# Will this change to a Trainium2 kernel pass its check?

The kernel runs 3 model parts in a row (siglip, confl, internlm) on the 8 cores of one Trainium2 chip. It is written with Tile and Bass and kept as a source tree under src/, which a build step joins into one file. The check builds it, runs it in the instruction-level simulator with the race detector on, and compares the outputs with a reference. The source before the change passes.

## The change

~~~diff
--- a/src/common/attention.py
+++ b/src/common/attention.py
@@ -24,18 +24,18 @@
     v.drain()
     v.tensor_scalar(P, P, sm[:, 2:3], None, ALU.mult).then_inc(s.at_p, 1)
 def turn(nc, a, s, n, i):
-    t, P, ps = nc.tensor, a["P"][:, i % 3, :], a.b16(5 + i % 2, 512)
+    t, P, ps = nc.tensor, a["P"][:, i % 3, :], a.f32(5 + i % 2)
     t.wait_ge(s.at_p, n + i + 1)
     if n + i > 1:
         t.wait_ge(s.at_c, n + i - 1)
     for c in range(4):
-        x = t.transpose(ps[:, c * 128 : c * 128 + 128], P[:, c * 128 : c * 128 + 128], a["ident"][:, :])
+        x = t.matmul(ps[:, c * 128 : c * 128 + 128], P[:, c * 128 : c * 128 + 128], a["ident"][:, :], start=True, stop=True, skip_group_check=True)
     x.then_inc(s.at_t, 1)
 def keep(nc, a, s, n, i):
     nc.scalar.wait_ge(s.at_t, n + i + 1)
     if n + i > 1:
         nc.scalar.wait_ge(s.at_v, n + i - 1)
-    nc.scalar.copy(a["PT"][:, i % 2, :], a.b16(5 + i % 2, 512)).then_inc(s.at_c, 1)
+    nc.scalar.copy(a["PT"][:, i % 2, :], a.f32(5 + i % 2)).then_inc(s.at_c, 1)
 def region(a, i, dh, rows):
     lo = rows * (i % 2)
     return a.bank[PV[i // 4][i % 2]][lo : lo + dh, 0:256]
--- a/src/common/consts.py
+++ b/src/common/consts.py
@@ -7,8 +7,6 @@
     p.memset(ident[:, :], 1.0)
     p.drain()
     p.affine_select(ident[:, :], ident[:, :], [[-1, 128]], ALU.is_equal, 0.0, base=0, channel_multiplier=1).then_inc(s.con_pool, 1)
-    v.memset(a["rowS"][:, :], 0.0).then_inc(s.con_rows, 1)
-    v.memset(a["rowC"][:, :], 0.0).then_inc(s.con_rows, 1)
     for i, value in enumerate((0.0, 1e-06, 0.0, 1e-05)):
         v.memset(a["eps"][:, i : i + 1], value)
     v.memset(sel[:, :, :], 0.0)
--- a/src/common/plan.py
+++ b/src/common/plan.py
@@ -14,7 +14,7 @@
 def tables():
     yield chain(0, 2176, ("ident", [128, 128], BF), ("sel", [128, 2, 32], BF), ("gsum", [128, 128], F), ("selg", [4, 128], BF), ("perm", [128, 128], BF),
                 ("fold", [128, 32], F), ("ident32", [128, 128], F), ("eps", [128, 4], F))
-    yield chain(2176, 11072, ("colS", [128, 48], BF), ("colC", [128, 96], BF), ("rowS", [128, 128], BF), ("rowC", [128, 128], BF), ("vecS", [128, 64], F), ("vecC", [128, 128], F),
+    yield chain(2176, 11072, ("colS", [128, 18], BF), ("vecS", [128, 64], F), ("vecC", [128, 128], F),
                 ("brow", [4, 8, 288], BF), ("gout", [128, 2, 256], F), ("qkvb", [128, 6], F))
     yield chain(11072, 22528, ("xown", [128, 2, 288], F), ("xn0", [128, 288], BF), ("xn1", [128, 288], BF), ("tmp0", [128, 288], F), ("tmp1", [128, 288], F),
                 ("xt0", [128, 288], BF), ("xt1", [128, 288], BF), ("hsend0", [128, 288], BF), ("hsend1", [128, 288], BF), ("st", [128, 2, 6], F),
@@ -39,4 +39,6 @@
                 ("cw_pw1", [128, 2, 8, 128], BF), ("cw_pw2", [128, 1, 1024], BF), ("cw_f2up", [128, 8, 512], BF), ("cw_f2down", [128, 4, 1024], BF))
     yield chain(128480, 144864, ("iw_qkv", [128, 16, 512], BF))
     yield chain(175584, SLAB, ("kTc", [128, 128, 128], BF), ("ics", [128, 2, 64], BF))
+    yield chain(175584, SLAB, ("rowC", [1, 14336], BF))
+    yield chain(144864, 175584, ("rowS", [1, 5632], BF))
 
--- a/src/common/sems.py
+++ b/src/common/sems.py
@@ -1,6 +1,6 @@
 LOCAL = """up_pe up_act dn_pe dn_act dn_dve
 at_s at_m at_e at_p at_t at_c at_v at_x
-con_pool con_dve con_rows fin fin1 fin2 res_in vec_in2 n1_dve n1_pe n1_evd n1_act qk_pe qk_dve qk_act v_pe v_act v_dve res_pe res_act
+con_pool con_dve col_act fin fin1 fin2 res_in vec_in2 n1_dve n1_pe n1_evd n1_act qk_pe qk_dve qk_act v_pe v_act v_dve res_pe res_act
 vec_in cst_dve cst_pool vec_pe vec_dve rot_pe rot_dve rot_act tab_pe tab_dve
 glu_pe glu_act glu_dve cv_pe cv_dve cv_tr cv_act
 sent kt_pe kt_act il_pe il_dve il_act fold_dve il_fold fold_pe fold_w hand_pe y_dve""".split()
--- a/src/common/vectors.py
+++ b/src/common/vectors.py
@@ -3,32 +3,34 @@
 ALU = mybir.AluOpType
 class Vectors:
     def __init__(self):
-        self.width, self.nrows, self.col, self.loads, self.rows = 0, 0, {}, [], {}
-    def columns(self, name, ap, parts=128):
-        k = ap.shape[0] // parts
-        self.col[name] = self.width
-        self.loads.append((False, slice(0, parts), slice(self.width, self.width + k), ap.rearrange("(p k) -> p k", p=parts)))
-        self.width += k
-    def row(self, name, ap):
-        n, w = ap.shape
-        self.rows[name] = self.nrows
-        self.loads.append((True, slice(self.nrows, self.nrows + n), slice(0, w), ap))
-        self.nrows += n
-    def close(self):
-        self.col |= {n: self.width + r for n, r in self.rows.items()}
-def load(eng, vec, cols, rows, sem):
-    for turned, p, f, ap in vec.loads:
-        eng.dma_start(out=(rows if turned else cols)[p, f], in_=ap).then_inc(sem, 16)
-def finish(nc, a, vec, cols, rows, out, bank, loaded, pe, dve, gains=()):
-    v, ps, n, w = nc.vector, a.b16(bank, 128), vec.nrows, vec.width
-    nc.tensor.wait_ge(*loaded)
-    nc.tensor.transpose(ps[:, 0:n], rows[0:n, :], a["ident"][0:n, 0:n]).then_inc(pe[0], 1)
-    v.wait_ge(*loaded)
-    v.tensor_copy(out[:, 0:w], cols[:, 0:w])
-    v.wait_ge(pe[0], pe[1] + 1)
-    x = v.tensor_copy(out[:, w : w + n], ps[:, 0:n])
+        self.n, self.w, self.col, self.loads, self.cuts = 0, 0, {}, [], []
+    def add(self, name, ap, k=1, blocks=1):
+        n = ap.shape[0]
+        self.col[name] = self.w
+        self.loads.append((self.n, n, ap))
+        for b in range(blocks):
+            m = n // blocks
+            for c in range(k):
+                self.cuts.append((self.w, self.n + b * m + c, m // k, k))
+                self.w += 1
+        self.n += n
+def load(eng, vec, row, sem):
+    for lo, n, ap in vec.loads:
+        eng.dma_start(out=row[:, lo : lo + n], in_=ap.rearrange("(r n) -> r n", r=1)).then_inc(sem, 16)
+def columns(nc, a, vec, row, bank, loaded, sem, part=slice(None)):
+    t, one = nc.tensor, a["ident"][0:1, 0:1]
+    if not part.start:
+        t.matmul(a.f32(bank, vec.w), a["ident"][:, :], a["sel"][:, 0, 16:17].broadcast_to([128, vec.w]), start=True, stop=True, skip_group_check=True)
+    t.wait_ge(*loaded)
+    for w, lo, n, k in vec.cuts[part]:
+        x = t.matmul(a.f32(bank)[0:n, w : w + 1], row[:, lo : lo + (n - 1) * k + 1 : k], one, start=True, stop=True, skip_group_check=True)
+    x.then_inc(sem, 1)
+def keep(nc, a, vec, bank, out, ready, sem, gains=()):
+    v = nc.vector
+    v.wait_ge(*ready)
+    x = v.tensor_copy(out[:, 0 : vec.w], a.f32(bank, vec.w))
     v.drain()
     for lo, hi in gains:
         x = v.tensor_scalar(out[:, lo:hi], out[:, lo:hi], FACTOR, None, ALU.mult)
-    x.then_inc(dve[0], 1)
+    x.then_inc(sem, 1)
 
--- a/src/confl/plan.py
+++ b/src/confl/plan.py
@@ -4,13 +4,15 @@
 GAINS = ("g_f1", "g_a", "g_c", "g_f2")
 def vectors(vec, ins, pid):
     g = lambda n: ins[f"confl_{n}"]
-    for n in GAINS + ("b_f1", "b_a", "b_c", "b_f2", "b_f1up", "b_f2up"):
-        vec.columns(n, g(n))
+    for n in GAINS + ("b_f1", "b_a", "b_c", "b_f2"):
+        vec.add(n, g(n), 8)
+    for n in ("b_f1up", "b_f2up"):
+        vec.add(n, g(n), 4)
     for n in ("b_q", "b_k", "b_v", "g_dw", "b_dw"):
-        vec.row(n, g(n).rearrange("(h e) -> h e", h=1))
+        vec.add(n, g(n))
     for i, n in enumerate(("b_u", "b_gate")):
-        vec.row(n, g("b_pw1")[bass.ds(pid * 128 + 1024 * i, 128)].rearrange("(h e) -> h e", h=1))
-    vec.row("taps", g("taps"))
+        vec.add(n, g("b_pw1")[bass.ds(pid * 128 + 1024 * i, 128)])
+    vec.add("taps", g("taps").rearrange("j c -> (j c)"), 1, 15)
 def rows(w, k):
     return w.rearrange("(p c) n -> p c n", c=k)
 def load(nc, a, stream, ins, pid):
@@ -23,7 +25,7 @@
         put(WQ + i, a["cw_qkv"][:, i, :, :], rows(g(f"w_{n}"), 8))
     put(WO, a["cw_o"][:, :, :], rows(g("w_o"), 1))
     for i, n in enumerate(("cos", "sin")):
-        put(COS + i, a["cs"][:, i, :, :], g(n).rearrange("(t p) e -> p t e", p=128))
+        put(COS + i, a["cs"][:, i, :, :], g(n).rearrange("(p t) e -> p t e", t=4))
     row("b_f1down")
     row("b_o")
     for i in range(2):
--- a/src/confl/tables.py
+++ b/src/confl/tables.py
@@ -31,8 +31,8 @@
         x = t.matmul(a.f32(4)[:, i * 256 : i * 256 + 256], a["selg"][:, :], a["brow"][:, 6 + i, 0:256], start=True, stop=True, skip_group_check=True)
     x.then_inc(s.tab_pe, 1)
     v.wait_ge(s.tab_pe, 2)
-    v.tensor_copy(a["cosT"][:, :], a.b16(7)[:, 0:512])
-    v.tensor_copy(a["sinT"][:, :], a.b16(7)[:, 512:1024])
+    for i, dst in enumerate((a["cosT"], a["sinT"])):
+        v.tensor_copy(dst[:, :].rearrange("e (p t) -> e t p", t=4), a.b16(7)[:, 512 * i : 512 * i + 512].rearrange("e (t p) -> e t p", t=4))
     v.tensor_scalar(a["gout"][:, 0, :], a.f32(4, 256), FACTOR, None, ALU.mult)
     v.tensor_copy(a["gout"][:, 1, :], a.f32(4)[:, 256:512]).then_inc(s.tab_dve, 1)
 
--- a/src/internlm/keys.py
+++ b/src/internlm/keys.py
@@ -7,9 +7,9 @@
         ps, n = a.b16(banks[i]), 2 * c + i
         if n > 1:
             t.wait_ge(s.kt_act, n - 1)
-        for b in range(GROUP):
-            x = t.transpose(ps[:, b * 128 : b * 128 + 128], a["kTc"][:, GROUP * n + b, :], a["ident"][:, :])
+        for i_s in range(GROUP):
+            x = t.transpose(ps[:, i_s * 128 : i_s * 128 + 128], a["kTc"][:, GROUP * n + i_s, :], a["ident"][:, :])
         x.then_inc(s.kt_pe, 1)
         nc.scalar.wait_ge(s.kt_pe, n + 1)
-        nc.scalar.copy(a["kTc"][:, GROUP * n : GROUP * n + GROUP, :].rearrange("p b s -> p (b s)"), ps).then_inc(s.kt_act, 1)
+        nc.scalar.copy(a["kTc"][:, GROUP * n : GROUP * n + GROUP, :].rearrange("p s b -> p (s b)"), ps).then_inc(s.kt_act, 1)
 
--- a/src/internlm/plan.py
+++ b/src/internlm/plan.py
@@ -1,14 +1,13 @@
 KEYS = 32
-VALS = KEYS + 8
-W = VALS + 2
-VALS2 = W + 6
-WO, ICOS, ISIN = range(VALS2 + 2, VALS2 + 5)
+W = KEYS + 8
+VALS = W + 6
+WO, ICOS, ISIN = range(W + 8, W + 11)
+VALS2 = W + 11
 KB, VB = 16, 32
 def vectors(vec, ins):
-    for i in range(2):
-        vec.columns(f"ilm_g{i}", ins["internlm_g_a"][1024 * i : 1024 * i + 1024])
+    vec.add("ilm_g", ins["internlm_g_a"], 8, 2)
 def keys(nc, a, stream, ins):
-    src = ins["internlm_k_past"].rearrange("b k s e -> s (b k) e")
+    src = ins["internlm_k_past"].rearrange("b k s e -> b (k s) e")
     for c in range(8):
         stream.load(nc.sync, KEYS + c, a["kTc"][:, KB * c : KB * c + KB, :], src[:, KB * c : KB * c + KB, :])
 def values(nc, a, stream, ins, part):
--- a/src/internlm/scores.py
+++ b/src/internlm/scores.py
@@ -9,7 +9,7 @@
     t.wait_ge(s.il_dve, 4)
     t.wait_ge(s.kt_act, 16)
     for b in range(B):
-        x = t.matmul(out[:, b, :], a["kTc"][:, b, :], a["qI"][:, b, :], start=b == 0, stop=b == B - 1, skip_group_check=True)
+        x = t.matmul(out[:, b, :], a["kTc"][:, :, b], a["qI"][:, b, :], start=b == 0, stop=b == B - 1, skip_group_check=True)
     x.then_inc(s.il_pe, 1)
     nc.scalar.wait_ge(s.il_pe, 4)
     nc.scalar.copy(a["sT"][:, :], ps).then_inc(s.il_act, 1)
--- a/src/schedule.py
+++ b/src/schedule.py
@@ -19,55 +19,56 @@
 LATER = "y2 mixI y1_0 hI it1 it2 rot vN snew qb qI sT im isum iP iPb idiag iPT".split()
 def prologue(nc, a, s, stream, ins, vs, vc):
     splan.vectors(vs, ins)
+    vectors.load(nc.gpsimd, vs, a["rowS"], s.vec_in)
     splan.load(nc, a, stream, ins)
-    nc.scalar.wait_ge(s.con_rows, 1)
-    vectors.load(nc.scalar, vs, a["colS"], a["rowS"], s.vec_in)
     consts.make(nc, a, s)
     pid = nc.sync.partition_id()
     entry.residual_load(nc, a, s, ins, pid)
     splan.load_rest(nc, a, stream, ins)
     cplan.vectors(vc, ins, pid)
     iplan.vectors(vc, ins)
-    vc.close()
+    vectors.load(nc.sync, vc, a["rowC"], s.vec_in2)
+    nc.sync.wait_ge(s.vec_dve, 1)
     cplan.load(nc, a, stream, ins, pid)
-    nc.sync.wait_ge(s.con_rows, 2)
-    vectors.load(nc.sync, vc, a["colC"], a["rowC"], s.vec_in2)
+    nc.sync.wait_ge(s.vec_pe, 3)
     iplan.keys(nc, a, stream, ins)
     nc.tensor.wait_ge(s.con_dve, 1)
-    warm(nc, a, 20, 4)
+    vectors.columns(nc, a, vs, a["rowS"], 7, (s.vec_in, 16 * len(vs.loads)), s.vec_pe, slice(0, 18))
+    nc.scalar.wait_ge(s.vec_pe, 1)
+    nc.scalar.copy(a["colS"][:, :], a.f32(7, 18)).then_inc(s.col_act, 1)
+    nc.tensor.wait_ge(s.col_act, 1)
+    vectors.columns(nc, a, vs, a["rowS"], 7, (s.vec_in, 16 * len(vs.loads)), s.vec_pe, slice(18, None))
+    vectors.columns(nc, a, vc, a["rowC"], 3, (s.vec_in2, 16 * len(vc.loads)), s.vec_pe)
 def later_loads(nc, a, s, stream, ins):
-    nc.sync.wait_ge(s.v_pe, 4)
-    iplan.values(nc, a, stream, ins, 0)
     nc.sync.wait_ge(s.gat[1], 48)
     iplan.weights(nc, a, stream, ins)
+    iplan.values(nc, a, stream, ins, 0)
+    iplan.last(nc, a, stream, ins)
+    nc.sync.wait_ge(s.gat[1], 96)
     iplan.values(nc, a, stream, ins, 1)
-    iplan.last(nc, a, stream, ins)
 def blocks(nc, a, s, stream, vs, vc, full):
     S, C = (lambda n: a["vecS"][:, vs.col[n] :]), (lambda n: a["vecC"][:, vc.col[n] :])
     C1 = lambda n: C(n)[:, 0:1]
-    raw = lambda n: a["colS"][:, vs.col[n] : vs.col[n] + 9]
     key = lambda c: keys.chunk(nc, a, s, stream, c, (4, 7))
     got = lambda h, k, row, factor: chain.collect(nc, a, s, h, k, cplan.ROW[row][1], factor, stream.at(cplan.ROW[row][0]))
     take = lambda h: chain.handover(nc, a, s, h, 1, 288, stream.at(splan.BD))
     go = lambda h, k, n: chain.settle(nc, a, s, h, k, C(f"g_{n}"), C(f"b_{n}"))
-    loaded, g = (s.vec_in, 16 * len(vs.loads)), vs.col["g_m"]
+    g = vs.col["g_m"]
+    gains = [(vc.col[n], vc.col[n] + w) for n, w in (("g_f1", 32), ("ilm_g", 16), ("g_dw", 1))]
     def finish():
-        vectors.finish(nc, a, vs, a["colS"], a["rowS"], a["vecS"], 7, loaded, (s.vec_pe, 0), (s.vec_dve, 0), ((g, g + 9),))
-        nc.scalar.wait_ge(s.vec_dve, 1)
-        nc.vector.wait_ge(s.vec_dve, 1)
-        nc.tensor.wait_ge(s.vec_dve, 1)
-    siglip.start(nc, a, s, stream, loaded, raw("b_a"), raw("g_a"), S("b_q"), finish)
+        vectors.keep(nc, a, vs, 7, a["vecS"], (s.vec_pe, 2), s.vec_dve, ((g, g + 9),))
+        vectors.keep(nc, a, vc, 3, a["vecC"], (s.vec_pe, 3), s.vec_dve, gains)
+        nc.scalar.wait_ge(s.vec_dve, 2)
+        nc.tensor.wait_ge(s.vec_dve, 2)
+    siglip.start(nc, a, s, stream, S("b_q"), finish)
     siglip.mixes(nc, a, s, stream, S("g_m"), S("b_m"))
     nc.tensor.wait_ge(s.at_x, 4)
     key(0)
     up_bias = a["vecS"][:, vs.col["b_up"] : vs.col["b_up"] + 4], S("b_up_t")
     siglip.up(nc, a, s, stream, 0, up_bias)
-    gains = [(vc.col[n], vc.col[n] + 8) for n in cplan.GAINS + ("ilm_g0", "ilm_g1")] + [(vc.col["g_dw"], vc.col["g_dw"] + 1)]
     nc.tensor.wait_ge(s.kt_act, 2)
-    vectors.finish(nc, a, vc, a["colC"], a["rowC"], a["vecC"], 4, (s.vec_in2, 16 * len(vc.loads)), (s.vec_pe, 1), (s.vec_dve, 1), gains)
     tables.expand(nc, a, s, stream, C("taps"))
     siglip.down(nc, a, s, stream, 0)
-    nc.tensor.wait_ge(s.vec_dve, 2)
     tables.turn(nc, a, s, stream)
     siglip.up(nc, a, s, stream, 1, up_bias)
     take(0)
@@ -100,9 +101,9 @@
     for h in range(2):
         conv.glu(nc, a, s, stream, h, 4, C1)
     nc.tensor.wait_ge(s.kt_act, 6)
-    iqkv.fold(nc, a, s, stream, C("ilm_g0"), 0)
+    iqkv.fold(nc, a, s, stream, C("ilm_g"), 0)
     conv.taps(nc, a, s)
-    iqkv.fold(nc, a, s, stream, C("ilm_g1"), 1)
+    iqkv.fold(nc, a, s, stream, C("ilm_g")[:, 8:], 1)
     warm(nc, a, 20, 2)
     conv.norm(nc, a, s, C1)
     for h in range(2):
--- a/src/siglip/layer.py
+++ b/src/siglip/layer.py
@@ -3,17 +3,15 @@
 from src.siglip import entry, plan, qkv
 from src.siglip.config import D, DH, FF, K, W
 ACT = mybir.ActivationFunctionType
-def start(nc, a, s, stream, loaded, bias, gain, rows, finish):
-    nc.tensor.wait_ge(*loaded)
-    qkv.fold(nc, a, s, stream, bias)
+def start(nc, a, s, stream, rows, finish):
+    qkv.fold(nc, a, s, stream)
     entry.residual(nc, a, s)
     for pair in range(2):
         for j in range(2):
             entry.statistics(nc, a, 2 * pair + j, stream.at(plan.X0 + 2 * pair + j))
         entry.normalize(nc, a, s, pair)
         if pair == 0:
-            nc.vector.wait_ge(*loaded)
-            qkv.scale(nc, a, s, gain)
+            qkv.scale(nc, a, s)
         for j in range(2):
             entry.turn(nc, a, s, 2 * pair + j)
             entry.keep(nc, a, s, 2 * pair + j)
--- a/src/siglip/plan.py
+++ b/src/siglip/plan.py
@@ -1,14 +1,13 @@
-from src.siglip.config import DH, QKV
+from src.siglip.config import DH
 X0, X1, X2, X3, WQ, WK, WV, WO, UP, DOWN, DOWN_T, BO, BD = range(13)
 def vectors(vec, ins):
     g = lambda n: ins[f"siglip_{n}"]
-    for n in ("g_a", "b_a", "g_m", "b_m"):
-        vec.columns(n, g(n))
-    vec.columns("b_up", g("b_up")[0:512])
+    for n in ("b_a", "g_a", "g_m", "b_m"):
+        vec.add(n, g(n), 9)
     for n in ("b_q", "b_k", "b_v"):
-        vec.row(n, g(n).rearrange("(h e) -> h e", e=DH))
-    vec.row("b_up_t", g("b_up")[512:538].rearrange("(h e) -> h e", h=1))
-    vec.close()
+        vec.add(n, g(n), 1, 2)
+    vec.add("b_up", g("b_up")[0:512], 4)
+    vec.add("b_up_t", g("b_up")[512:538])
 def rows(w, k):
     return w.rearrange("(p c) n -> p c n", c=k)
 def load(nc, a, stream, ins):
@@ -16,8 +15,8 @@
     x = g("x").rearrange("(t p) n -> p t n", p=128)
     for t, eng in enumerate((nc.sync, nc.scalar, nc.sync, nc.scalar)):
         stream.load(eng, X0 + t, a["xnat"][:, t, :], x[:, t, :])
-    for i, n in enumerate(("w_q", "w_k", "w_v")):
-        stream.load(nc.sync, WQ + i, a["sw_qkv"][:, i, :, :], rows(g(n), 9))
+    for i, (n, eng) in enumerate((("w_q", nc.sync), ("w_k", nc.scalar), ("w_v", nc.sync))):
+        stream.load(eng, WQ + i, a["sw_qkv"][:, i, :, :], rows(g(n), 9))
 def load_rest(nc, a, stream, ins):
     g = lambda n: ins[f"siglip_{n}"]
     put = lambda i, out, in_: stream.load(nc.sync, i, out, in_)
--- a/src/siglip/qkv.py
+++ b/src/siglip/qkv.py
@@ -4,8 +4,9 @@
 ALU = mybir.AluOpType
 ACT = mybir.ActivationFunctionType
 BANKS = (4, 7, 5, 6)
-def fold(nc, a, s, stream, bias):
-    t, w, ps = nc.tensor, a["sw_qkv"], a.f32(4, 6)
+def fold(nc, a, s, stream):
+    t, w, ps, bias = nc.tensor, a["sw_qkv"], a.f32(4, 6), a["colS"][:, 0:9]
+    t.wait_ge(s.col_act, 1)
     for i in range(3):
         t.wait_ge(*stream.at(plan.WQ + i))
         for hd in range(HEADS):
@@ -13,8 +14,9 @@
             for c in range(K):
                 x = t.matmul(out, w[:, i, c, hd * DH : hd * DH + DH], bias[:, c : c + 1], start=c == 0, stop=c == K - 1, skip_group_check=True)
         x.then_inc(s.fold_pe, 1)
-def scale(nc, a, s, gain):
-    w = a["sw_qkv"]
+def scale(nc, a, s):
+    w, gain = a["sw_qkv"], a["colS"][:, 9:18]
+    nc.vector.wait_ge(s.col_act, 1)
     for i in range(3):
         nc.vector.wait_ge(s.fold_pe, i + 1)
         nc.vector.tensor_tensor(w[:, i, :, :], w[:, i, :, :], gain.unsqueeze(2).broadcast_to([128, K, QKV]), ALU.mult).then_inc(s.fold_w, 1)
~~~

## Review

The change moves the bias and gain vectors into single-row tiles rowS and rowC and turns them by matrix products. Where does the memory plan place those rows, and which other tiles share their byte ranges?

~~~text
$ cat -n src/common/plan.py | sed -n '1,60p'
1	from concourse import mybir
2	BF, F = mybir.dt.bfloat16, mybir.dt.float32
3	SLAB = 208896
4	def chain(o, end, *items):
5	    out = {}
6	    for name, shape, dtype in items:
7	        n = 4 if dtype == F else 2
8	        for s in shape[1:]:
9	            n *= s
10	        out[name] = (o, shape, dtype)
11	        o += -(-n // 32) * 32
12	    assert o <= end, (items[0][0], o, end)
13	    return out
14	def tables():
15	    yield chain(0, 2176, ("ident", [128, 128], BF), ("sel", [128, 2, 32], BF), ("gsum", [128, 128], F), ("selg", [4, 128], BF), ("perm", [128, 128], BF),
16	                ("fold", [128, 32], F), ("ident32", [128, 128], F), ("eps", [128, 4], F))
17	    yield chain(2176, 11072, ("colS", [128, 48], BF), ("colC", [128, 96], BF), ("rowS", [128, 128], BF), ("rowC", [128, 128], BF), ("vecS", [128, 64], F), ("vecC", [128, 128], F),
18	                ("brow", [4, 8, 288], BF), ("gout", [128, 2, 256], F), ("qkvb", [128, 6], F))
19	    yield chain(11072, 22528, ("xown", [128, 2, 288], F), ("xn0", [128, 288], BF), ("xn1", [128, 288], BF), ("tmp0", [128, 288], F), ("tmp1", [128, 288], F),
20	                ("xt0", [128, 288], BF), ("xt1", [128, 288], BF), ("hsend0", [128, 288], BF), ("hsend1", [128, 288], BF), ("st", [128, 2, 6], F),
21	                ("mv", [128, 2, 2], F), ("tot", [128, 2, 4], F), ("nw", [128, 2, 2, 4], F), ("y0_0", [128, 288], BF), ("y0_1", [128, 288], BF), ("y1_0", [128, 256], BF), ("y1_1", [128, 256], BF), ("y2", [128, 256], BF))
22	    yield chain(22528, 55296, ("hall0", [128, 8, 288], BF), ("hall1", [128, 8, 288], BF), ("part0", [128, 2, 1152], BF), ("part1", [128, 2, 1152], BF),
23	                ("recv0", [128, 2, 1152], BF), ("recv1", [128, 2, 1152], BF), ("hid0", [128, 5, 256], BF), ("hid1", [128, 5, 256], BF))
24	    yield chain(22528, 50176, ("h1", [128, 9, 512], BF), ("xnat", [128, 4, 1152], BF), ("xn1_0", [128, 1152], BF), ("xn1_1", [128, 1152], BF),
25	                ("st1", [128, 4, 3, 6], F), ("mv1", [128, 4, 2], F), ("nx1", [128, 2, 2], F), ("nw1", [128, 2, 2, 2], F), ("x64", [64, 1152], BF))
26	    yield chain(55296, 67776, ("qT", [128, 2, 512], BF), ("kT", [128, 2, 512], BF), ("V", [128, 4, 144], BF), ("P", [128, 3, 512], BF),
27	                ("PT", [128, 2, 512], BF), ("mixT", [128, 2, 512], BF), ("sm", [128, 4, 4], F))
28	    yield chain(67776, 86272, ("cs", [128, 2, 4, 32], BF), ("cexp", [128, 8, 128], BF), ("cosT", [128, 512], BF), ("sinT", [128, 512], BF), ("swap", [128, 128], BF),
29	                ("diag", [128, 15, 128], BF), ("uT", [128, 526], BF), ("qraw", [128, 512], BF), ("kraw", [128, 512], BF), ("vraw", [128, 2, 256], BF), ("rt", [128, 2, 256], F),
30	                ("sig", [128, 2, 256], F), ("cst", [128, 4, 6], F), ("cmv", [128, 4, 2], F), ("csq", [128, 2, 4], F), ("ctot", [128, 2, 4], F), ("cstall", [128, 8, 8], F), ("cn", [128, 4, 128], BF))
31	    yield chain(67776, 86272, ("hI", [128, 8, 128], BF), ("it1", [128, 384], F), ("it2", [128, 384], F), ("rot", [128, 384], F), ("vN", [128, 128], BF),
32	                ("snew", [128, 2], F), ("qb", [128, 256], BF), ("qI", [128, 128, 2], BF), ("sT", [128, 256], F), ("im", [128, 4], F), ("isum", [128, 8], F),
33	                ("iP", [128, 2, 128], F), ("iPb", [128, 2, 128], BF), ("idiag", [128, 2, 128], BF), ("iPT", [128, 128, 2], BF), ("mixI", [128, 256], BF))
34	    yield chain(94880, 128480, ("sw_qkv", [128, 3, 9, 144], BF), ("sw_o", [72, 2, 1152], BF), ("sw_up", [128, 9, 538], BF), ("sw_down", [128, 5, 1152], BF))
35	    yield chain(86272, 102656, ("vC0", [128, 64, 128], BF))
36	    yield chain(102656, 110848, ("iw_o", [128, 2, 2048], BF))
37	    yield chain(112096, 128480, ("vC1", [128, 64, 128], BF))
38	    yield chain(128480, 175584, ("cw_f1up", [128, 8, 512], BF), ("cw_f1down", [128, 4, 1024], BF), ("cw_qkv", [128, 3, 8, 128], BF), ("cw_o", [128, 1, 1024], BF),
39	                ("cw_pw1", [128, 2, 8, 128], BF), ("cw_pw2", [128, 1, 1024], BF), ("cw_f2up", [128, 8, 512], BF), ("cw_f2down", [128, 4, 1024], BF))
40	    yield chain(128480, 144864, ("iw_qkv", [128, 16, 512], BF))
41	    yield chain(175584, SLAB, ("kTc", [128, 128, 128], BF), ("ics", [128, 2, 64], BF))
~~~

The plan places rowC at 175584, the base of kTc, and rowS at 144864, the base of cw_qkv since cw_f1up and cw_f1down take 8192 bytes each from 128480. In what order do the prologue and blocks issue the loads, waits and uses before the change?

~~~text
$ cat -n src/schedule.py | sed -n '1,80p'
1	from concourse import mybir
2	from src.common import consts, outputs, plan, vectors
3	from src.common.arena import Arena
4	from src.common.sems import Sems
5	from src.common.stream import Stream
6	from src.common.warm import warm
7	from src.confl import attn, chain, conv, ff, tables
8	from src.confl import plan as cplan
9	from src.confl import qkv as cqkv
10	from src.internlm import keys, mix, scores, spread
11	from src.internlm import plan as iplan
12	from src.internlm import qkv as iqkv
13	from src.siglip import entry
14	from src.siglip import layer as siglip
15	from src.siglip import plan as splan
16	BF = mybir.dt.bfloat16
17	TAIL = "hI it1 it2 rot vN snew qb qI sT im isum iP iPb idiag iPT hall1 ident ident32 ics iw_qkv kTc xown recv0 sel selg brow st mv tot nw gout gsum eps y1_0 y1_1"
18	LAST = "vN idiag iPT vC0 vC1 mixI iw_o part0 recv0 perm y1_1 sel y2"
19	LATER = "y2 mixI y1_0 hI it1 it2 rot vN snew qb qI sT im isum iP iPb idiag iPT".split()
20	def prologue(nc, a, s, stream, ins, vs, vc):
21	    splan.vectors(vs, ins)
22	    splan.load(nc, a, stream, ins)
23	    nc.scalar.wait_ge(s.con_rows, 1)
24	    vectors.load(nc.scalar, vs, a["colS"], a["rowS"], s.vec_in)
25	    consts.make(nc, a, s)
26	    pid = nc.sync.partition_id()
27	    entry.residual_load(nc, a, s, ins, pid)
28	    splan.load_rest(nc, a, stream, ins)
29	    cplan.vectors(vc, ins, pid)
30	    iplan.vectors(vc, ins)
31	    vc.close()
32	    cplan.load(nc, a, stream, ins, pid)
33	    nc.sync.wait_ge(s.con_rows, 2)
34	    vectors.load(nc.sync, vc, a["colC"], a["rowC"], s.vec_in2)
35	    iplan.keys(nc, a, stream, ins)
36	    nc.tensor.wait_ge(s.con_dve, 1)
37	    warm(nc, a, 20, 4)
38	def later_loads(nc, a, s, stream, ins):
39	    nc.sync.wait_ge(s.v_pe, 4)
40	    iplan.values(nc, a, stream, ins, 0)
41	    nc.sync.wait_ge(s.gat[1], 48)
42	    iplan.weights(nc, a, stream, ins)
43	    iplan.values(nc, a, stream, ins, 1)
44	    iplan.last(nc, a, stream, ins)
45	def blocks(nc, a, s, stream, vs, vc, full):
46	    S, C = (lambda n: a["vecS"][:, vs.col[n] :]), (lambda n: a["vecC"][:, vc.col[n] :])
47	    C1 = lambda n: C(n)[:, 0:1]
48	    raw = lambda n: a["colS"][:, vs.col[n] : vs.col[n] + 9]
49	    key = lambda c: keys.chunk(nc, a, s, stream, c, (4, 7))
50	    got = lambda h, k, row, factor: chain.collect(nc, a, s, h, k, cplan.ROW[row][1], factor, stream.at(cplan.ROW[row][0]))
51	    take = lambda h: chain.handover(nc, a, s, h, 1, 288, stream.at(splan.BD))
52	    go = lambda h, k, n: chain.settle(nc, a, s, h, k, C(f"g_{n}"), C(f"b_{n}"))
53	    loaded, g = (s.vec_in, 16 * len(vs.loads)), vs.col["g_m"]
54	    def finish():
55	        vectors.finish(nc, a, vs, a["colS"], a["rowS"], a["vecS"], 7, loaded, (s.vec_pe, 0), (s.vec_dve, 0), ((g, g + 9),))
56	        nc.scalar.wait_ge(s.vec_dve, 1)
57	        nc.vector.wait_ge(s.vec_dve, 1)
58	        nc.tensor.wait_ge(s.vec_dve, 1)
59	    siglip.start(nc, a, s, stream, loaded, raw("b_a"), raw("g_a"), S("b_q"), finish)
60	    siglip.mixes(nc, a, s, stream, S("g_m"), S("b_m"))
61	    nc.tensor.wait_ge(s.at_x, 4)
62	    key(0)
63	    up_bias = a["vecS"][:, vs.col["b_up"] : vs.col["b_up"] + 4], S("b_up_t")
64	    siglip.up(nc, a, s, stream, 0, up_bias)
65	    gains = [(vc.col[n], vc.col[n] + 8) for n in cplan.GAINS + ("ilm_g0", "ilm_g1")] + [(vc.col["g_dw"], vc.col["g_dw"] + 1)]
66	    nc.tensor.wait_ge(s.kt_act, 2)
67	    vectors.finish(nc, a, vc, a["colC"], a["rowC"], a["vecC"], 4, (s.vec_in2, 16 * len(vc.loads)), (s.vec_pe, 1), (s.vec_dve, 1), gains)
68	    tables.expand(nc, a, s, stream, C("taps"))
69	    siglip.down(nc, a, s, stream, 0)
70	    nc.tensor.wait_ge(s.vec_dve, 2)
71	    tables.turn(nc, a, s, stream)
72	    siglip.up(nc, a, s, stream, 1, up_bias)
73	    take(0)
74	    siglip.down(nc, a, s, stream, 1, (lambda: go(0, 1, "f1"),))
75	    up1 = lambda h: ff.up(nc, a, s, stream, h, "f1", 10 + 4 * h, 2, C("b_f1up"), cplan.F1UP)
76	    down1 = lambda h, *hooks: ff.down(nc, a, s, stream, h, "f1", 10 + 4 * h, (24 + 4 * h, 18 + 4 * h, 6), cplan.F1DOWN, hooks)
77	    up1(0)
78	    take(1)
79	    down1(0, lambda: go(1, 1, "f1"))
80	    ff.send(nc, a, s, 0)
~~~

The listed schedule loads the confl weights through cplan.load before the vc vectors. Which tiles does that load fill, in which order and on which queues?

~~~text
$ cat -n src/confl/plan.py | sed -n '1,60p'
1	from concourse import bass
2	(F1UP, F1DOWN, WQ, WK, WV, WO, COS, SIN, B_F1, B_O, PW1U, PW1G, PW2, B_PW2, F2UP, F2DOWN, B_F2, G_OUT, B_OUT) = range(13, 32)
3	ROW = {"b_f1down": (B_F1, 2), "b_o": (B_O, 3), "b_pw2": (B_PW2, 4), "b_f2down": (B_F2, 5), "g_out": (G_OUT, 6), "b_out": (B_OUT, 7)}
4	GAINS = ("g_f1", "g_a", "g_c", "g_f2")
5	def vectors(vec, ins, pid):
6	    g = lambda n: ins[f"confl_{n}"]
7	    for n in GAINS + ("b_f1", "b_a", "b_c", "b_f2", "b_f1up", "b_f2up"):
8	        vec.columns(n, g(n))
9	    for n in ("b_q", "b_k", "b_v", "g_dw", "b_dw"):
10	        vec.row(n, g(n).rearrange("(h e) -> h e", h=1))
11	    for i, n in enumerate(("b_u", "b_gate")):
12	        vec.row(n, g("b_pw1")[bass.ds(pid * 128 + 1024 * i, 128)].rearrange("(h e) -> h e", h=1))
13	    vec.row("taps", g("taps"))
14	def rows(w, k):
15	    return w.rearrange("(p c) n -> p c n", c=k)
16	def load(nc, a, stream, ins, pid):
17	    g = lambda n: ins[f"confl_{n}"]
18	    put = lambda i, out, in_: stream.load(nc.sync, i, out, in_)
19	    row = lambda n: put(ROW[n][0], a["brow"][:, ROW[n][1], 0:256], g(n).rearrange("(g w) -> g w", g=4))
20	    put(F1UP, a["cw_f1up"][:, :, :], rows(g("w_f1up"), 8))
21	    put(F1DOWN, a["cw_f1down"][:, :, :], rows(g("w_f1down"), 4))
22	    for i, n in enumerate("qkv"):
23	        put(WQ + i, a["cw_qkv"][:, i, :, :], rows(g(f"w_{n}"), 8))
24	    put(WO, a["cw_o"][:, :, :], rows(g("w_o"), 1))
25	    for i, n in enumerate(("cos", "sin")):
26	        put(COS + i, a["cs"][:, i, :, :], g(n).rearrange("(t p) e -> p t e", p=128))
27	    row("b_f1down")
28	    row("b_o")
29	    for i in range(2):
30	        put(PW1U + i, a["cw_pw1"][:, i, :, :], rows(g("w_pw1"), 8)[:, :, bass.ds(pid * 128 + 1024 * i, 128)])
31	    put(PW2, a["cw_pw2"][:, :, :], rows(g("w_pw2"), 1))
32	    row("b_pw2")
33	    put(F2UP, a["cw_f2up"][:, :, :], rows(g("w_f2up"), 8))
34	    put(F2DOWN, a["cw_f2down"][:, :, :], rows(g("w_f2down"), 4))
35	    for n in ("b_f2down", "g_out", "b_out"):
36	        row(n)
~~~

Hazards: rowS and rowC bytes, banks 3, 7 and 4 reused, the removed warm, the key layout. The prologue drops warm(nc, a, 20, 4), so a bank 4 region that warm wrote first may now be read unwritten. What does siglip qkv read from bank 4 and write to its banks?

~~~text
$ cat -n src/siglip/qkv.py | sed -n '1,60p'
1	from concourse import mybir
2	from src.siglip import plan
3	from src.siglip.config import DH, HEADS, K, QKV, SCALE
4	ALU = mybir.AluOpType
5	ACT = mybir.ActivationFunctionType
6	BANKS = (4, 7, 5, 6)
7	def fold(nc, a, s, stream, bias):
8	    t, w, ps = nc.tensor, a["sw_qkv"], a.f32(4, 6)
9	    for i in range(3):
10	        t.wait_ge(*stream.at(plan.WQ + i))
11	        for hd in range(HEADS):
12	            out = ps[0:DH, 2 * i + hd : 2 * i + hd + 1]
13	            for c in range(K):
14	                x = t.matmul(out, w[:, i, c, hd * DH : hd * DH + DH], bias[:, c : c + 1], start=c == 0, stop=c == K - 1, skip_group_check=True)
15	        x.then_inc(s.fold_pe, 1)
16	def scale(nc, a, s, gain):
17	    w = a["sw_qkv"]
18	    for i in range(3):
19	        nc.vector.wait_ge(s.fold_pe, i + 1)
20	        nc.vector.tensor_tensor(w[:, i, :, :], w[:, i, :, :], gain.unsqueeze(2).broadcast_to([128, K, QKV]), ALU.mult).then_inc(s.fold_w, 1)
21	def biases(nc, a, s, rows):
22	    nc.vector.wait_ge(s.fold_pe, 3)
23	    nc.vector.tensor_tensor(a["qkvb"][0:DH, :], a.f32(4, 6)[0:DH, :], rows[0:DH, 0:6], ALU.add).then_inc(s.fold_dve, 1)
24	def keys(nc, a, s, h):
25	    t, h1, w = nc.tensor, a["h1"], a["sw_qkv"]
26	    t.wait_ge(s.n1_act, 2 * h + 2)
27	    t.wait_ge(s.n1_evd, 2 * h + 2)
28	    if not h:
29	        t.wait_ge(s.fold_dve, 1)
30	        t.wait_ge(s.res_act, 2)
31	    for g in range(4):
32	        i, hd = g // 2, g % 2
33	        t.wait_ge(s.fold_w, i + 1)
34	        ps = a.f32(BANKS[g])[0:DH, h * 256 : h * 256 + 256]
35	        for c in range(K):
36	            x = t.matmul(ps, w[:, i, c, hd * DH : hd * DH + DH], h1[:, c, h * 256 : h * 256 + 256], start=c == 0, stop=c == K - 1, skip_group_check=True)
37	        x.then_inc(s.qk_pe, 1)
38	def keep(nc, a, s):
39	    for g in range(4):
40	        i, hd = g // 2, g % 2
41	        ps, b = a.f32(BANKS[g])[0:DH, :], a["qkvb"][0:DH, g : g + 1]
42	        if i:
43	            nc.scalar.wait_ge(s.qk_pe, 5 + g)
44	            nc.scalar.activation(a["kT"][0:DH, hd, :], ps, ACT.Identity, bias=b).then_inc(s.qk_act, 1)
45	        else:
46	            nc.vector.wait_ge(s.qk_pe, 5 + g)
47	            nc.vector.tensor_scalar(a["qT"][0:DH, hd, :], ps, b, SCALE, ALU.add, ALU.mult).then_inc(s.qk_dve, 1)
48	def values(nc, a, s):
49	    t, h1, w = nc.tensor, a["h1"], a["sw_qkv"]
50	    t.wait_ge(s.fold_w, 3)
51	    for u in range(4):
52	        ps = a.f32(u, QKV)
53	        for c in range(K):
54	            x = t.matmul(ps, h1[:, c, u * 128 : u * 128 + 128], w[:, 2, c, :], start=c == 0, stop=c == K - 1)
55	        x.then_inc(s.v_pe, 1)
56	        eng, sem = ((nc.scalar, s.v_act), (nc.vector, s.v_dve))[u % 2]
57	        eng.wait_ge(s.v_pe, u + 1)
58	        (eng.tensor_copy if u % 2 else eng.copy)(a["V"][:, u, 0:QKV], ps).then_inc(sem, 1)
~~~

The qkv lines show biases reading bank 4 on DH partitions, all written by fold. Hazard: banks 3 and 7 must hold the turned vectors until keep copies them. Where in siglip.start is finish called, and what runs on the engines before it?

~~~text
$ cat -n src/siglip/layer.py | sed -n '1,70p'
1	from concourse import mybir
2	from src.common import attention, exchange, mlp, own
3	from src.siglip import entry, plan, qkv
4	from src.siglip.config import D, DH, FF, K, W
5	ACT = mybir.ActivationFunctionType
6	def start(nc, a, s, stream, loaded, bias, gain, rows, finish):
7	    nc.tensor.wait_ge(*loaded)
8	    qkv.fold(nc, a, s, stream, bias)
9	    entry.residual(nc, a, s)
10	    for pair in range(2):
11	        for j in range(2):
12	            entry.statistics(nc, a, 2 * pair + j, stream.at(plan.X0 + 2 * pair + j))
13	        entry.normalize(nc, a, s, pair)
14	        if pair == 0:
15	            nc.vector.wait_ge(*loaded)
16	            qkv.scale(nc, a, s, gain)
17	        for j in range(2):
18	            entry.turn(nc, a, s, 2 * pair + j)
19	            entry.keep(nc, a, s, 2 * pair + j)
20	        if pair == 0:
21	            finish()
22	            qkv.biases(nc, a, s, rows)
23	        qkv.keys(nc, a, s, pair)
24	    qkv.keep(nc, a, s)
25	    qkv.values(nc, a, s)
26	def mixes(nc, a, s, stream, gain, bias_m):
27	    q = lambda hd, t: a["qT"][0:DH, hd, t * 128 : t * 128 + 128]
28	    k = lambda hd: a["kT"][0:DH, hd, :]
29	    v = lambda c, hd: a["V"][:, c, hd * DH : hd * DH + DH]
30	    mix = lambda hd, h: a["mixT"][0:DH, hd, h * 256 : h * 256 + 256]
31	    bias = lambda hd: a["qkvb"][0:DH, 4 + hd : 5 + hd]
32	    nc.tensor.wait_ge(s.qk_dve, 2)
33	    nc.tensor.wait_ge(s.qk_act, 2)
34	    nc.tensor.wait_ge(s.v_act, 2)
35	    nc.tensor.wait_ge(s.v_dve, 2)
36	    nc.gpsimd.wait_ge(s.v_pe, 4)
37	    exchange.credit(nc, s, s.free, *(a[n][:] for n in ("recv0", "recv1", "hall0", "hall1")))
38	    nc.gpsimd.wait_ge(s.free, exchange.ARRIVE)
39	    hooks = {5: lambda: project(nc, a, s, stream, 0), 8: lambda: collect(nc, a, s, stream, 0)}
40	    nc.vector.wait_ge(s.res_act, 2)
41	    attention.run(nc, a, s, 0, q, k, v, mix, bias, DH, 0, hooks)
42	    project(nc, a, s, stream, 1, lambda: spread(nc, a, s, 0, gain, bias_m))
43	    collect(nc, a, s, stream, 1)
44	    spread(nc, a, s, 1, gain, bias_m)
45	def project(nc, a, s, stream, h, *hooks):
46	    lhs = lambda m, u: a["mixT"][0:DH, m, h * 256 + u * 128 : h * 256 + u * 128 + 128]
47	    ready = [(s.at_x, 2 * h + 1), (s.at_x, 2 * h + 2)]
48	    mlp.down(nc, a, s, h, (6 * h, 3 * h, 3 * h), D, lhs, [DH, DH], a["sw_o"], ready, stream.at(plan.WO), True, hooks)
49	    exchange.scatter(nc, s, a[f"recv{h}"][:, :, :], a[f"part{h}"][:, :, :], s.sct[h])
50	def spread(nc, a, s, h, gain, bias):
51	    own.average(nc, a, s, h, 0, a["eps"][:, 0:2])
52	    own.normalize(nc, a, s, h, 0, W, gain, bias)
53	    nc.gpsimd.wait_ge(s.own_dve[h], 2)
54	    exchange.gather(nc, s, a[f"hall{h}"][:, :, 0:W], a[f"hsend{h}"][:, 0:W], s.gat[h])
55	def up(nc, a, s, stream, h, bias):
56	    cols = a["sw_up"][:, :, 0:512].rearrange("p c (q m) -> p c m q", m=4)
57	    w = lambda c, m: cols[:, c, m, :] if m < 4 else a["sw_up"][:, c, 512:538]
58	    mlp.up(nc, a, s, h, 5 * h, K, w, FF, ACT.Gelu_apprx_tanh, lambda m: bias[0][:, m : m + 1] if m < 4 else bias[1][:, 0:1], 1, stream.at(plan.UP))
59	def down(nc, a, s, stream, h, hooks=()):
60	    lhs = lambda m, u: a[f"hid{h}"][0 : FF[m], m, u * 128 : u * 128 + 128]
61	    ready = [(s.up_act, 5 * h + m + 1) for m in range(5)]
62	    nc.tensor.wait_ge(*stream.at(plan.DOWN_T))
63	    mlp.down(nc, a, s, h, (12 + 6 * h, 6 + 6 * h, 6), D, lhs, FF, a["sw_down"], ready, stream.at(plan.DOWN), False, hooks)
64	    exchange.scatter(nc, s, a[f"recv{h}"][:, :, :], a[f"part{h}"][:, :, :], s.sct[h])
65	def collect(nc, a, s, stream, h):
66	    own.total(nc, a, s, h, 0, W, a["brow"][:, 0, 0:W], stream.at(plan.BO))
67	    own.update(nc, a, s, h, 0, W)
~~~

Hazard: the entry code may use banks 3 or 7 before finish copies them. Which banks and waits do residual, statistics, normalize, turn and keep use?

~~~text
$ cat -n src/siglip/entry.py | sed -n '1,80p'
1	from concourse import bass, mybir
2	from src.common.rsqrt import FACTOR, rsqrt
3	from src.siglip import plan
4	from src.siglip.config import EPS, K, W
5	ALU = mybir.AluOpType
6	CUT = 5
7	def statistics(nc, a, t, loaded):
8	    v, x, st = nc.vector, a["xnat"][:, t, :], a["st1"][:, t, :, :]
9	    v.wait_ge(*loaded)
10	    for i in range(3):
11	        v.bn_stats(st[:, i, :], x[:, i * 384 : i * 384 + 384])
12	    v.drain()
13	    v.bn_aggr(a["mv1"][:, t, :], st)
14	def normalize(nc, a, s, pair):
15	    v, mv, nx = nc.vector, a["mv1"], a["nx1"][:, pair, :]
16	    v.drain()
17	    v.tensor_scalar(nx, mv[:, 2 * pair : 2 * pair + 2, 1], -1.0, -EPS, ALU.mult, ALU.add)
18	    r = rsqrt(v, nx, a["nw1"][:, pair, :, :])
19	    v.drain()
20	    v.tensor_scalar(r, r, FACTOR, None, ALU.mult)
21	    v.drain()
22	    for j in range(2):
23	        t = 2 * pair + j
24	        if pair:
25	            v.wait_ge(s.n1_pe, 2 * j + 2)
26	        v.tensor_scalar(a[f"xn1_{j}"][:, :], a["xnat"][:, t, :], mv[:, t, 0:1], r[:, j : j + 1], ALU.subtract, ALU.mult).then_inc(s.n1_dve, 1)
27	def turn(nc, a, s, t):
28	    p, xn = nc.tensor, a[f"xn1_{t % 2}"][:, :].rearrange("r (p c) -> r c p", c=K)
29	    p.wait_ge(s.n1_dve, t + 1)
30	    for first, last, b, sem in ((0, CUT, 0, s.n1_act), (CUT, K, 2, s.n1_evd)):
31	        if t > 1:
32	            p.wait_ge(sem, t - 1)
33	        for c in range(first, last):
34	            o = (c - first) * 128
35	            i = p.transpose(a.b16(b + t % 2)[:, o : o + 128], xn[:, c, :], a["ident"][:, :])
36	        i.then_inc(s.n1_pe, 1)
37	def keep(nc, a, s, t):
38	    out = a["h1"][:, :, t * 128 : t * 128 + 128]
39	    view = lambda b, n: a.b16(b + t % 2)[:, 0 : n * 128].rearrange("p (c t) -> p c t", c=n)
40	    nc.scalar.wait_ge(s.n1_pe, 2 * t + 1)
41	    nc.scalar.copy(out[:, 0:CUT, :], view(0, CUT)).then_inc(s.n1_act, 1)
42	    nc.vector.wait_ge(s.n1_pe, 2 * t + 2)
43	    nc.vector.tensor_copy(out[:, CUT:K, :], view(2, K - CUT)).then_inc(s.n1_evd, 1)
44	def residual_load(nc, a, s, ins, pid):
45	    for t in range(4):
46	        nc.sync.dma_start(out=a["x64"][16 * t : 16 * t + 16, :], in_=ins["siglip_x"][bass.ds(pid * 16 + 128 * t, 16), :]).then_inc(s.res_in, 16)
47	def residual(nc, a, s):
48	    nc.tensor.wait_ge(s.res_in, 64)
49	    for h in range(2):
50	        ps, r = a.f32(5 + h, W), slice(32 * h, 32 * h + 32)
51	        for g in range(4):
52	            i = nc.tensor.matmul(ps[32 * g : 32 * g + 32, :], a["ident"][r, r], a["x64"][r, W * g : W * g + W], start=True, stop=True, skip_group_check=True)
53	        i.then_inc(s.res_pe, 1)
54	        nc.scalar.wait_ge(s.res_pe, h + 1)
55	        nc.scalar.copy(a["xown"][:, h, 0:W], ps).then_inc(s.res_act, 1)
~~~

The entry lines show turn(1) filling bank 2+1=3 with 4*128 two-byte columns from its start, and siglip.start calls finish only after both turns of pair 0, so the vc columns in bank 3 may be lost. How does the Arena map b16 and f32 to bank bytes?

~~~text
$ grep -rnE . src/common/arena.py
1:import math
2:from concourse import mybir
3:BF16, F32 = mybir.dt.bfloat16, mybir.dt.float32
4:SIZE = {BF16: 2, F32: 4}
5:BANKS = 8
6:class Arena:
7:    def __init__(self, nc, nbytes):
8:        self.nc = nc
9:        slab = nc.alloc_sbuf_tensor("arena", [128, nbytes], mybir.dt.uint8)
10:        self.base, self.nbytes = nc.lookup_mloc(slab).addr, nbytes
11:        self.t = {}
12:        self.bank = [nc.alloc_psum_tensor(f"bank{i}", [128, 512], F32) for i in range(BANKS)]
13:    def place(self, table):
14:        for name, (offset, shape, dtype) in table.items():
15:            need = math.prod(shape[1:]) * SIZE[dtype]
16:            assert offset % 32 == 0 and offset + need <= self.nbytes, (name, offset, need)
17:            assert name not in self.t, name
18:            self.t[name] = self.nc.alloc_sbuf_tensor_at(name, shape, dtype, offset=self.base + offset)
19:    def listed(self, names, banks, without=()):
20:        names = [n for n in self.t if n not in without] if names is None else names.split()
21:        return [self.t[n][(slice(None),) * len(self.t[n].shape)] for n in names] + [self.bank[b][:, :] for b in banks]
22:    def __getitem__(self, name):
23:        return self.t[name]
24:    def f32(self, i, n=512):
25:        return self.bank[i][:, 0:n]
26:    def b16(self, i, n=1024):
27:        return self.bank[i][:, :].bitcast(BF16)[:, 0:n]
~~~

The Arena lines show b16 and f32 both starting at byte 0 of one bank, so turn(1) on bank 3 covers the vc columns. The key layout is next: the change has kTc read in scores and transposed in keys. Which batch, row and view dimensions do scores use, so that the s-major key layout can be checked?

~~~text
$ cat -n src/internlm/scores.py | sed -n '1,30p'
1	from concourse import mybir
2	from src.internlm.config import B, SCALE
3	ALU = mybir.AluOpType
4	ACT = mybir.ActivationFunctionType
5	AX = mybir.AxisListType
6	def cached(nc, a, s):
7	    t, ps = nc.tensor, a.f32(2, 256)
8	    out = ps.rearrange("p (g b) -> p b g", g=2)
9	    t.wait_ge(s.il_dve, 4)
10	    t.wait_ge(s.kt_act, 16)
11	    for b in range(B):
12	        x = t.matmul(out[:, b, :], a["kTc"][:, b, :], a["qI"][:, b, :], start=b == 0, stop=b == B - 1, skip_group_check=True)
13	    x.then_inc(s.il_pe, 1)
14	    nc.scalar.wait_ge(s.il_pe, 4)
15	    nc.scalar.copy(a["sT"][:, :], ps).then_inc(s.il_act, 1)
16	    t.wait_ge(s.il_act, 3)
17	    for g in range(2):
18	        x = t.transpose(a.f32(3, 256)[:, g * 128 : g * 128 + 128], a["sT"][:, g * 128 : g * 128 + 128], a["ident32"][:, :])
19	    x.then_inc(s.il_pe, 1)
20	def softmax(nc, a, s):
21	    v, sc = a.f32(3, 256).rearrange("p (g s) -> p g s", g=2), nc.scalar
22	    d, m, sn, t = nc.vector, a["im"], a["snew"], a["isum"]
23	    d.wait_ge(s.il_pe, 5)
24	    d.tensor_reduce(m[:, 0:2], v, AX.X, ALU.max)
25	    d.drain()
26	    d.tensor_tensor(m[:, 0:2], m[:, 0:2], sn[:, 0:2], ALU.max)
27	    d.drain()
28	    d.tensor_scalar(m[:, 2:4], m[:, 0:2], -SCALE, None, ALU.mult).then_inc(s.il_dve, 1)
29	    sc.wait_ge(s.il_dve, 5)
30	    for g in range(2):
~~~

The entry lines used K and CUT without the value of K. What are D, K, DH, HEADS, W and the FF sizes, which decide how many columns turn(1) writes into bank 3 and how wide the vectors are?

~~~text
$ grep -rnE '^(D|K|B|GROUP|DH|HEADS|W|FF|QKV|EPS|SCALE|CUT|D, |DH,|B,|K,).*=|FACTOR =' src
src/schedule.py:16:BF = mybir.dt.bfloat16
src/internlm/config.py:1:B, E, GQ, S = 128, 128, 2, 128
src/internlm/config.py:2:K = 16
src/internlm/config.py:3:SCALE, EPS = 0.088388348, 1e-06
src/internlm/spread.py:7:BANK = 6
src/internlm/plan.py:1:KEYS = 32
src/internlm/plan.py:3:W = VALS + 2
src/internlm/plan.py:5:WO, ICOS, ISIN = range(VALS2 + 2, VALS2 + 5)
src/internlm/plan.py:6:KB, VB = 16, 32
src/internlm/keys.py:2:GROUP = 8
src/common/arena.py:3:BF16, F32 = mybir.dt.bfloat16, mybir.dt.float32
src/common/arena.py:5:BANKS = 8
src/common/plan.py:2:BF, F = mybir.dt.bfloat16, mybir.dt.float32
src/common/own.py:5:BANK = 5
src/common/rsqrt.py:5:B, FACTOR = 3 / C**2, 0.5 * C**3
src/confl/config.py:1:D, K, W = 1024, 8, 256
src/confl/config.py:2:DH, HEADS = 64, 2
src/confl/config.py:3:SCALE, EPS = 0.125, 1e-05
src/confl/config.py:4:FF = [128] * 4
src/siglip/config.py:1:D, K, W = 1152, 9, 288
src/siglip/config.py:2:DH, HEADS, QKV = 72, 2, 144
src/siglip/config.py:3:SCALE, EPS = 0.11785113, 1e-06
src/siglip/config.py:4:FF = [128, 128, 128, 128, 26]
src/siglip/qkv.py:6:BANKS = (4, 7, 5, 6)
src/siglip/entry.py:6:CUT = 5
~~~

The scores lines show the matmul contracts kTc at fixed b. Does the keys file transpose in place through banks 4 and 7 with GROUP 8, so that reading kTc at stride b gives the same operand?

~~~text
$ cat -n src/internlm/keys.py | sed -n '1,15p'
1	from src.internlm import plan
2	GROUP = 8
3	def chunk(nc, a, s, stream, c, banks):
4	    t = nc.tensor
5	    t.wait_ge(*stream.at(plan.KEYS + c))
6	    for i in range(2):
7	        ps, n = a.b16(banks[i]), 2 * c + i
8	        if n > 1:
9	            t.wait_ge(s.kt_act, n - 1)
10	        for b in range(GROUP):
11	            x = t.transpose(ps[:, b * 128 : b * 128 + 128], a["kTc"][:, GROUP * n + b, :], a["ident"][:, :])
12	        x.then_inc(s.kt_pe, 1)
13	        nc.scalar.wait_ge(s.kt_pe, n + 1)
14	        nc.scalar.copy(a["kTc"][:, GROUP * n : GROUP * n + GROUP, :].rearrange("p b s -> p (b s)"), ps).then_inc(s.kt_act, 1)
~~~

The keys lines confirm the in-place transposes in groups of 8. Which outcome does the check report for the changed kernel, given the overwritten bank 3?

## Verdict

1. The change turns all vc vectors into bank 3 during the prologue (vectors.columns, rowC), and DVE copies them to vecC in finish. Before, vectors.finish turned the vc rows into bank 4 and copied them at once, after siglip.up 0.
2. siglip/layer.py lines 17-21 run entry.turn and entry.keep for tiles 0 and 1 before finish. entry.py lines 30-35 put the second part of tile 1 into a.b16(2 + 1), columns 0 to 511 (K 9 minus CUT 5, times 128), thus 1024 bytes. arena.py lines 24-27 start f32 and b16 at the same byte. The vc columns are 110 floats, 440 bytes, so all are overwritten by xn1 values on the same engine.
3. DVE keep waits n1_pe before finish, and PE waits vec_dve 2 before turn(3), so everything is ordered: no race, and the bytes of bank 3 that the copy reads are all written. vecC gets pairs of bf16 read as float: finite, wrong gains, biases and taps.
4. rowS and rowC overlap cw_qkv and kTc; vec_dve 1 and vec_pe 3 guard the later loads. Bank 7 is held by vec_dve 2 until qkv.keys.
5. The kTc order matches on both sides.
6. Open: the input shapes were not read, and that no NaN arises was only judged likely.

Forecast: wrong values.

## The check

~~~text
tile_stack_siglip_confl_internlm.py: 37 modules, 1306 lines
Relative error of output 0 in the simulator: 3.739e-03
Relative error of output 1 in the simulator: 1.195e+00
Relative error of output 2 in the simulator: 1.222e+00
E   AssertionError: relative error 1.194516e+00 > 2e-2 in output 1
E   assert 1.1945160211556494 < 0.02
1 failed
~~~

## Finding the cause

The check reports relative errors of 1.195 and 1.222 in outputs 1 and 2, while output 0 is within tolerance, as expected if the vc columns alone are lost. Does turning the vc row only after tile 1 has left bank 3 restore outputs 1 and 2?

The message names wrong values in output 1. The prologue's added call vectors.columns(nc, a, vc, a["rowC"], 3, ...) writes 110 float columns, 440 bytes, into bank 3. Then siglip.start runs entry.turn(1), whose second group (entry.py lines 30 to 35) transposes 4 pieces of 128 bf16 columns, 1024 bytes, into bank 2 + 1 from byte 0. Finish comes only after that, so vectors.keep copies xn1 data into vecC as the gains, biases and taps of the later layers. All steps are ordered, so no race appears. The patch keeps bank 3 and places the turn of the vc row after DVE has emptied it of tile 1, which n1_evd 2 marks, and before the copy.

~~~diff
--- a/src/schedule.py
+++ b/src/schedule.py
@@ -38,7 +38,6 @@
     nc.scalar.copy(a["colS"][:, :], a.f32(7, 18)).then_inc(s.col_act, 1)
     nc.tensor.wait_ge(s.col_act, 1)
     vectors.columns(nc, a, vs, a["rowS"], 7, (s.vec_in, 16 * len(vs.loads)), s.vec_pe, slice(18, None))
-    vectors.columns(nc, a, vc, a["rowC"], 3, (s.vec_in2, 16 * len(vc.loads)), s.vec_pe)
 def later_loads(nc, a, s, stream, ins):
     nc.sync.wait_ge(s.gat[1], 48)
     iplan.weights(nc, a, stream, ins)
@@ -57,6 +56,8 @@
     gains = [(vc.col[n], vc.col[n] + w) for n, w in (("g_f1", 32), ("ilm_g", 16), ("g_dw", 1))]
     def finish():
         vectors.keep(nc, a, vs, 7, a["vecS"], (s.vec_pe, 2), s.vec_dve, ((g, g + 9),))
+        nc.tensor.wait_ge(s.n1_evd, 2)
+        vectors.columns(nc, a, vc, a["rowC"], 3, (s.vec_in2, 16 * len(vc.loads)), s.vec_pe)
         vectors.keep(nc, a, vc, 3, a["vecC"], (s.vec_pe, 3), s.vec_dve, gains)
         nc.scalar.wait_ge(s.vec_dve, 2)
         nc.tensor.wait_ge(s.vec_dve, 2)
~~~

The check likely passes: vecC receives the vc columns, since turn(3) writes bank 3 only after the tensor engine has waited for vec_dve 2. The sync waits on vec_dve 1 and vec_pe 3 still form no cycle, and all three outputs likely fall below 2e-2.

~~~text
tile_stack_siglip_confl_internlm.py: 37 modules, 1307 lines
Relative error of output 0 in the simulator: 3.739e-03
Relative error of output 1 in the simulator: 5.089e-03
Relative error of output 2 in the simulator: 6.544e-03
1 passed
~~~

The fix was run again with one part left out at a time (lines of the changed kernel):
- src/schedule.py:41: needed; without it: E   concourse.bass_interp.WorkerRaceCondition: Worker process crashed during simulation: 1 (exit code 1), 2 (exit code 1), 3 (exit code 1), 4 (exit code 1), 5 (exit code 1), 6 (exit code 1), 7 (exit c
- src/schedule.py:60: needed; without it: E   concourse.bass_interp.DeadlockException: Deadlock detected!

## Why

The change calls vectors.columns for rowC in the prologue, which puts 110 float columns, 440 bytes, into bank 3. Before finish copied bank 3 into vecC, siglip.start ran entry.turn for tile 1, which transposes four 128-column bf16 pieces, 1024 bytes, into that bank from byte 0. So vecC received xn1 data as gains, biases and taps. The check named no race; outputs 1 and 2 had relative errors of 1.195 and 1.222. Moving the call into finish, behind n1_evd 2, made the check pass, which bears out the cause; no run tests that wait apart from the moved call.

To carry away: with no other write to their bank's bytes between turn and copy, the turned vc vectors arrived and the kernel passed; with entry.turn's write in between, it gave wrong values.

Read before the verdict: src/common/plan.py:1-60, src/schedule.py:1-80, src/confl/plan.py:1-60, src/siglip/qkv.py:1-60, src/siglip/layer.py:1-70, src/siglip/entry.py:1-80, src/internlm/scores.py:1-30, src/internlm/keys.py:1-15.
